# Will this change to a Trainium2 kernel pass its check?

The kernel runs 3 model parts in a row (gemma1b, dsv2, olmo1) on the 8 cores of one Trainium2 chip. It is written with Tile and Bass and kept as a source tree under src/, which a build step joins into one file. The check builds it, runs it in the instruction-level simulator with the race detector on, and compares the outputs with a reference. The source before the change passes.

## The change

~~~diff
--- a/src/gemma1b/keys.py
+++ b/src/gemma1b/keys.py
@@ -20,23 +20,24 @@
             nc.tensor.wait_ge(act.sem, counts[i])
             last = nc.tensor.matmul(b[0][:, :OWN], c.ones[:, :], m.ksq[:, i, :], start=i == 0, stop=i == 1)
         total = pe.up(last)
-        turned = entry.turn_queries(env, s, m)
         for part in range(2):
             for k in range(TILES):
                 last = nc.tensor.matmul(b[2][:, OWN * part : OWN * part + OWN], m.wv[:, k, 128 * part : 128 * part + 128], m.xgo[:, k, :], start=k == 0, stop=k == TILES - 1)
         values = pe.up(last)
+        turned = entry.turn_queries(env, s, m)
         shared = heads.share(nc, s, m.krs[:], b[7][:, :OWN], of_x)
+        root = heads.factor(nc, s, m.krs[:], b[0][:, :OWN], c.eps[:, 1:2], shared, total)
         first = norms.root(nc, s, m.rs[:], b[7][:, :OWN], c.eps[:, 4:5], (dve, shared), scale=1.0 / 1152)
         prod = m.kprod[:].rearrange("p (a b) t -> p a b t", a=2)
         terms = heads.products(nc, s, m.kraw, c.cs1, prod, raws)
-        heads.sums(nc, s, m.kraw, prod, terms)
-        root = heads.factor(nc, s, m.krs[:], b[0][:, :OWN], c.eps[:, 1:2], shared, total)
-        entry.leave_queries(env, s, m, t, 0, turned)
+        summed = heads.sums(nc, s, m.kraw, prod, terms)
+        nc.vector.wait_ge(dve.sem, summed)
         nc.vector.wait_ge(act.sem, root)
         dve.up(nc.vector.tensor_tensor(m.kvo[:, 0:2, :], m.kraw[:], norms.over_tiles(m.krs[:], 2), ALU.mult))
         nc.vector.wait_ge(act.sem, first)
         nc.vector.wait_ge(pe.sem, values)
         got = b[2][:, : 2 * OWN].rearrange("p (n t) -> p n t", n=2)
         s.free(dve, dve.up(nc.vector.tensor_tensor(m.kvo[:, 2:4, :], got, norms.over_tiles(m.rs[:], 2), ALU.mult)), m.kvo)
-        entry.leave_queries(env, s, m, t, 1, turned)
+        for g in range(2):
+            entry.leave_queries(env, s, m, t, g, turned)
 
~~~

## Review

The diff reorders the work in src/gemma1b/keys.py around entry.turn_queries, heads.factor, heads.sums and entry.leave_queries, and adds a wait on dve.sem. What does the whole of keys.py before the change place around these statements, and which banks and tiles does each use?

~~~text
$ cat -n src/gemma1b/keys.py | sed -n '1,60p'
1	from src.common import norms
2	from src.common.consts import ALU, gain
3	from src.gemma1b import entry, heads
4	from src.gemma1b.config import EARLY, OWN, TILES
5	def run(env, m, t):
6	    nc, lanes, c, b = env.nc, env.lanes, env.c, env.banks
7	    uses = [m.xgo, m.sq, m.wk0, m.wk1, m.wv, m.kprod, m.kraw, m.ksq, m.krs, m.rs, m.kvo, c.ones, c.gain, c.eps, c.cs1, *b[:4], b[7]]
8	    with lanes.section("gemma.keys", uses + entry.query_uses(env, m, t)) as s:
9	        pe, act, dve = s.pe, s.act, s.dve
10	        s.warm()
11	        ready = []
12	        for bank, part in ((b[1], 0), (b[3], 1)):
13	            for k in range(TILES):
14	                w = m.wk0[:, k, :] if k < EARLY else m.wk1[:, k - EARLY, :]
15	                last = nc.tensor.matmul(bank[:, :OWN], w[:, 128 * part : 128 * part + 128], m.xgo[:, k, :], start=k == 0, stop=k == TILES - 1)
16	            ready.append(pe.up(last))
17	        counts, raws = heads.leave(nc, s, m.ksq, m.kraw, b[1][:, :OWN], b[3][:, :OWN], gain(c, "gemma1b_g_kn"), ready)
18	        of_x = pe.up(norms.total(nc, c.ones, b[7][:, :OWN], lambda k: m.sq[:, k, :], TILES))
19	        for i in range(2):
20	            nc.tensor.wait_ge(act.sem, counts[i])
21	            last = nc.tensor.matmul(b[0][:, :OWN], c.ones[:, :], m.ksq[:, i, :], start=i == 0, stop=i == 1)
22	        total = pe.up(last)
23	        turned = entry.turn_queries(env, s, m)
24	        for part in range(2):
25	            for k in range(TILES):
26	                last = nc.tensor.matmul(b[2][:, OWN * part : OWN * part + OWN], m.wv[:, k, 128 * part : 128 * part + 128], m.xgo[:, k, :], start=k == 0, stop=k == TILES - 1)
27	        values = pe.up(last)
28	        shared = heads.share(nc, s, m.krs[:], b[7][:, :OWN], of_x)
29	        first = norms.root(nc, s, m.rs[:], b[7][:, :OWN], c.eps[:, 4:5], (dve, shared), scale=1.0 / 1152)
30	        prod = m.kprod[:].rearrange("p (a b) t -> p a b t", a=2)
31	        terms = heads.products(nc, s, m.kraw, c.cs1, prod, raws)
32	        heads.sums(nc, s, m.kraw, prod, terms)
33	        root = heads.factor(nc, s, m.krs[:], b[0][:, :OWN], c.eps[:, 1:2], shared, total)
34	        entry.leave_queries(env, s, m, t, 0, turned)
35	        nc.vector.wait_ge(act.sem, root)
36	        dve.up(nc.vector.tensor_tensor(m.kvo[:, 0:2, :], m.kraw[:], norms.over_tiles(m.krs[:], 2), ALU.mult))
37	        nc.vector.wait_ge(act.sem, first)
38	        nc.vector.wait_ge(pe.sem, values)
39	        got = b[2][:, : 2 * OWN].rearrange("p (n t) -> p n t", n=2)
40	        s.free(dve, dve.up(nc.vector.tensor_tensor(m.kvo[:, 2:4, :], got, norms.over_tiles(m.rs[:], 2), ALU.mult)), m.kvo)
41	        entry.leave_queries(env, s, m, t, 1, turned)
~~~

The diff calls heads.share, heads.factor, heads.products and heads.sums from keys.py. Which engine does each of these functions use, which tiles does it read and write, and what does heads.sums return?

~~~text
$ cat -n src/gemma1b/heads.py | sed -n '1,70p'
1	from src.common.consts import ACT, ALU
2	from src.common.norms import root
3	SHARE = 256 * 1e-6 / 1152
4	def leave(nc, s, sq, raw, lo, hi, gains, ready):
5	    squared, raws = [], []
6	    for i, bank in enumerate((lo, hi)):
7	        nc.scalar.wait_ge(s.pe.sem, ready[i])
8	        squared.append(s.act.up(nc.scalar.activation(sq[:, i, :], bank, ACT.Square)))
9	        raws.append(s.act.up(nc.scalar.activation(raw[:, i, :], bank, ACT.Copy, scale=gains[:, i : i + 1])))
10	    return squared, raws
11	def products(nc, s, raw, cs, prod, counts):
12	    dve, out = s.dve, []
13	    for half, other in ((0, 1), (1, 0)):
14	        nc.vector.wait_ge(s.act.sem, counts[half])
15	        dve.up(nc.vector.tensor_tensor(prod[:, half, half, :], raw[:, half, :], cs[:, 0, :], ALU.mult))
16	        out.append(dve.up(nc.vector.tensor_tensor(prod[:, other, half, :], raw[:, half, :], cs[:, 1, :], ALU.mult)))
17	    return out[1] - 1, out[1]
18	def sums(nc, s, out, prod, counts):
19	    nc.vector.wait_ge(s.dve.sem, counts[1])
20	    s.dve.up(nc.vector.tensor_tensor(out[:, 0, :], prod[:, 0, 0, :], prod[:, 0, 1, :], ALU.subtract))
21	    return s.dve.up(nc.vector.tensor_tensor(out[:, 1, :], prod[:, 1, 1, :], prod[:, 1, 0, :], ALU.add))
22	def share(nc, s, out, of_x, ready):
23	    nc.vector.wait_ge(s.pe.sem, ready)
24	    return s.dve.up(nc.vector.tensor_scalar(out, of_x, SHARE, None, ALU.mult))
25	def factor(nc, s, out, of_head, bias, shared, ready):
26	    nc.vector.wait_ge(s.dve.sem, shared)
27	    nc.vector.wait_ge(s.pe.sem, ready)
28	    both = s.dve.up(nc.vector.tensor_tensor(out, out, of_head, ALU.add))
29	    return root(nc, s, out, out, bias, (s.dve, both))
~~~

The diff moves entry.turn_queries after the value matmuls and both calls of entry.leave_queries to the end. Which engines, banks, tiles and semaphore waits do these two functions use?

~~~text
$ cat -n src/gemma1b/entry.py | sed -n '1,80p'
1	from concourse import bass
2	from src.common import norms
3	from src.common.arena import half
4	from src.common.consts import ALU, EPS
5	from src.gemma1b.config import OWN, ROWS, TILES
6	def own_rows(ins, m, pid):
7	    return m.xo, ins["gemma1b_x"].rearrange("(j c) d -> c j d", c=8)[bass.ds(pid, 1), :, :].rearrange("o j d -> (o j) d"), m.xo[:OWN, :]
8	def query_rows(ins, m, pid):
9	    mine = ins["gemma1b_x"].rearrange("(s g p) d -> s p g d", s=2, p=ROWS)[bass.ds(pid % 2, 1), :, :, :]
10	    return m.xq, mine.rearrange("o p g d -> (o p) g d"), m.xq[:ROWS, :, :]
11	def _turned(nc, s, bank, rows, tokens, ident):
12	    spread = rows.rearrange("t (p k) -> t k p", k=TILES)
13	    for k in range(TILES):
14	        last = nc.tensor.transpose(half(bank)[:, tokens * k : tokens * k + tokens], spread[:, k, :], ident)
15	    return s.pe.up(last), half(bank)[:, : tokens * TILES].rearrange("p (n t) -> p n t", n=TILES)
16	def own(env, m, t):
17	    nc, c, b = env.nc, env.c, env.banks
18	    with env.lanes.section("gemma.own", [m.xo, m.xgo, m.sq, t.norm, t.norm32, c.ident, c.ones, c.eps, b[6]]) as s:
19	        dve = s.dve
20	        nc.vector.memset(c.ones[:], 1.0)
21	        for i, value in enumerate(EPS):
22	            nc.vector.memset(c.eps[:, i : i + 1], value)
23	        full, x = _turned(nc, s, b[6], m.xo[:OWN, :], OWN, c.ident[:OWN, :OWN])
24	        got = dve.up(nc.vector.tensor_scalar(t.norm32[:], t.norm[:], 1.0, None, ALU.add))
25	        nc.vector.wait_ge(dve.sem, got)
26	        nc.vector.wait_ge(s.pe.sem, full)
27	        xg = dve.up(nc.vector.tensor_tensor(m.xgo[:], x, norms.over_tokens(t.norm32[:], OWN), ALU.mult))
28	        nc.scalar.wait_ge(dve.sem, xg)
29	        s.act.up(norms.squares(nc, m.sq[:], x))
30	        s.free(dve, xg, m.xgo, t.norm32)
31	def query_uses(env, m, t):
32	    return [m.xq, m.xgq, m.sqq, t.norm32, env.c.ident, env.banks[4], env.banks[5]]
33	def turn_queries(env, s, m):
34	    return [_turned(env.nc, s, env.banks[4 + g], m.xq[:ROWS, g, :], ROWS, env.c.ident[:ROWS, :ROWS]) for g in range(2)]
35	def leave_queries(env, s, m, t, g, turned):
36	    nc, (full, x) = env.nc, turned[g]
37	    at = slice(ROWS * g, ROWS * g + ROWS)
38	    nc.vector.wait_ge(s.pe.sem, full)
39	    xg = s.dve.up(nc.vector.tensor_tensor(m.xgq[:, :, at], x, norms.over_tokens(t.norm32[:], ROWS), ALU.mult))
40	    nc.scalar.wait_ge(s.dve.sem, xg)
41	    s.act.up(norms.squares(nc, m.sqq[:, :, at], x))
42	    if g:
43	        s.free(s.dve, xg, m.xgq)
44	def residual(env, m):
45	    nc, c, b = env.nc, env.c, env.banks
46	    with env.lanes.section("gemma.residual", [m.xo, m.xt, c.ident, b[7]]) as s:
47	        for k in range(TILES):
48	            last = nc.tensor.transpose(half(b[7])[:, 48 * k : 48 * k + 48], m.xo[:OWN, 128 * k : 128 * k + 128], c.ident[:OWN, :OWN])
49	        own = s.pe.up(last)
50	        nc.vector.wait_ge(s.pe.sem, own)
51	        s.dve.up(nc.vector.tensor_copy(m.xt[:].rearrange("p n t -> p (n t)"), half(b[7])[:, 0:432]))
~~~

In keys.py the old mult of line 36 followed the ACT wait on root, and keys.py lines 32-33 put sums before that factor (defined in heads.py lines 25-29); the diff adds a wait on summed. Open hazards: kraw read after sums, krs in place, bank 7 reads, the PE order of xq and wv, kprod or ksq bytes against xgq and sqq, early frees. Where are these tiles placed?

~~~text
$ grep -rnE 'kprod|kraw|\bksq|sqq|xgq|\bkrs|norm32|\bkvo|\bxq\b' src
src/gemma1b/queries.py:6:    uses = [m.xgq, m.sqq, m.wq, m.qprod, m.qraw, m.qsq, m.qt, m.rq, c.ones, c.gain, c.eps, c.csq, b[6], b[1], b[3]]
src/gemma1b/queries.py:12:                last = nc.tensor.matmul(bank[:, :Q], m.wq[:, k, 128 * part : 128 * part + 128], m.xgq[:, k, :], start=k == 0, stop=k == TILES - 1)
src/gemma1b/queries.py:21:                nc.tensor.matmul(b[3][:ROWS, 2 + g : 3 + g], m.sqq[:, k, rows], c.ones[:, 0:1], start=k == 0, stop=k == TILES - 1)
src/gemma1b/plan.py:18:    "kprod": (A + 6624, [128, 4, 48], F32),
src/gemma1b/plan.py:19:    "ksq": (A + 7392, [128, 2, 48], BF16),
src/gemma1b/plan.py:20:    "krs": (A + 7584, [128, 48], F32),
src/gemma1b/plan.py:21:    "kvo": (A + 7776, [128, 4, 48], BF16),
src/gemma1b/plan.py:24:    "xq": (W + 69312, [128, 2, 1152], BF16),
src/gemma1b/plan.py:25:    "sqq": (W + 73920, [128, 9, 192], BF16),
src/gemma1b/plan.py:26:    "xgq": (A + 20544, [128, 9, 192], BF16),
src/gemma1b/plan.py:39:    "kraw": (A + 27456, [128, 2, 48], F32),
src/gemma1b/entry.py:10:    return m.xq, mine.rearrange("o p g d -> (o p) g d"), m.xq[:ROWS, :, :]
src/gemma1b/entry.py:18:    with env.lanes.section("gemma.own", [m.xo, m.xgo, m.sq, t.norm, t.norm32, c.ident, c.ones, c.eps, b[6]]) as s:
src/gemma1b/entry.py:24:        got = dve.up(nc.vector.tensor_scalar(t.norm32[:], t.norm[:], 1.0, None, ALU.add))
src/gemma1b/entry.py:27:        xg = dve.up(nc.vector.tensor_tensor(m.xgo[:], x, norms.over_tokens(t.norm32[:], OWN), ALU.mult))
src/gemma1b/entry.py:30:        s.free(dve, xg, m.xgo, t.norm32)
src/gemma1b/entry.py:32:    return [m.xq, m.xgq, m.sqq, t.norm32, env.c.ident, env.banks[4], env.banks[5]]
src/gemma1b/entry.py:34:    return [_turned(env.nc, s, env.banks[4 + g], m.xq[:ROWS, g, :], ROWS, env.c.ident[:ROWS, :ROWS]) for g in range(2)]
src/gemma1b/entry.py:39:    xg = s.dve.up(nc.vector.tensor_tensor(m.xgq[:, :, at], x, norms.over_tokens(t.norm32[:], ROWS), ALU.mult))
src/gemma1b/entry.py:41:    s.act.up(norms.squares(nc, m.sqq[:, :, at], x))
src/gemma1b/entry.py:43:        s.free(s.dve, xg, m.xgq)
src/gemma1b/keys.py:7:    uses = [m.xgo, m.sq, m.wk0, m.wk1, m.wv, m.kprod, m.kraw, m.ksq, m.krs, m.rs, m.kvo, c.ones, c.gain, c.eps, c.cs1, *b[:4], b[7]]
src/gemma1b/keys.py:17:        counts, raws = heads.leave(nc, s, m.ksq, m.kraw, b[1][:, :OWN], b[3][:, :OWN], gain(c, "gemma1b_g_kn"), ready)
src/gemma1b/keys.py:21:            last = nc.tensor.matmul(b[0][:, :OWN], c.ones[:, :], m.ksq[:, i, :], start=i == 0, stop=i == 1)
src/gemma1b/keys.py:28:        shared = heads.share(nc, s, m.krs[:], b[7][:, :OWN], of_x)
src/gemma1b/keys.py:30:        prod = m.kprod[:].rearrange("p (a b) t -> p a b t", a=2)
src/gemma1b/keys.py:31:        terms = heads.products(nc, s, m.kraw, c.cs1, prod, raws)
src/gemma1b/keys.py:32:        heads.sums(nc, s, m.kraw, prod, terms)
src/gemma1b/keys.py:33:        root = heads.factor(nc, s, m.krs[:], b[0][:, :OWN], c.eps[:, 1:2], shared, total)
src/gemma1b/keys.py:36:        dve.up(nc.vector.tensor_tensor(m.kvo[:, 0:2, :], m.kraw[:], norms.over_tiles(m.krs[:], 2), ALU.mult))
src/gemma1b/keys.py:40:        s.free(dve, dve.up(nc.vector.tensor_tensor(m.kvo[:, 2:4, :], got, norms.over_tiles(m.rs[:], 2), ALU.mult)), m.kvo)
src/schedule.py:65:        r.gather(0, g.kvo[:])
src/common/setup.py:11:    "norm32": (AT + 11552, [128, 9], F32),
~~~

In keys.py lines 8-9 and 40 and in entry.py lines 42-43 the section supplies pe, act, dve and s.free. In which file are section, up, free and warm defined, so that the effect of the new last instructions can be read?

~~~text
$ grep -rnE 'def (section|up|free|warm|root|total|squares|over_tiles|over_tokens|half)\b' src
src/common/arena.py:21:def half(bank):
src/common/order.py:42:    def up(self, ins):
src/common/order.py:60:    def free(self, line, count, *tensors):
src/common/order.py:67:    def warm(self):
src/common/order.py:91:    def section(self, name, uses):
src/common/norms.py:2:def squares(nc, out, src):
src/common/norms.py:4:def total(nc, ones, bank, sq, tiles):
src/common/norms.py:8:def root(nc, s, out, bank, bias, ready, scale=1.0):
src/common/norms.py:14:def over_tiles(ap, tiles):
src/common/norms.py:16:def over_tokens(ap, tokens):
src/dsv2/queries.py:15:def squares(env, m):
~~~

The grep placed section, up, free and warm in src/common/order.py from line 42 to line 91, and kprod, ksq, krs, kvo, kraw and xgq in plan.py. How do up, free and section count the increments and order the end of a section?

~~~text
$ cat -n src/common/order.py | sed -n '1,80p'
1	ENGINES = {"pe": "tensor", "act": "scalar", "dve": "vector", "pool": "gpsimd"}
2	class Engine:
3	    def __init__(self, engines, line, engine):
4	        self.engines, self.line, self.engine, self.waits = engines, line, engine, []
5	    def wait_ge(self, sem, count):
6	        if self.engines.section:
7	            self.waits.append((sem, count))
8	        else:
9	            self.engine.wait_ge(sem, count)
10	    def flush(self):
11	        for sem, count in self.waits:
12	            self.engine.wait_ge(sem, count)
13	        self.waits = []
14	    def __getattr__(self, name):
15	        op = getattr(self.engine, name)
16	        section = self.engines.section
17	        if not section or not callable(op):
18	            return op
19	        def call(*args, **kwargs):
20	            first, self.waits = self.waits[:1], self.waits[1:]
21	            self.flush()
22	            ins = op(*args, **kwargs)
23	            for sem, count in first:
24	                ins.wait_op(sem, count, "sem-ge")
25	            section.lines[self.line].touch(ins, [*args, *kwargs.values()])
26	            return ins
27	        return call if name not in ("lower_ap", "preload_act_table_set") else op
28	class Engines:
29	    def __init__(self, nc):
30	        self.nc, self.section = nc, None
31	        for line, name in ENGINES.items():
32	            setattr(self, name, Engine(self, line, getattr(nc, name)))
33	    def __getattr__(self, name):
34	        return getattr(self.nc, name)
35	class Line:
36	    def __init__(self, sem):
37	        self.sem, self.n = sem, 0
38	        self.order, self.open, self.last = {}, [], {}
39	    def touch(self, ins, operands):
40	        self.order[ins.ins.name] = at = len(self.order)
41	        self.open += [(at, x.tensor.name) for x in operands if hasattr(x, "tensor")]
42	    def up(self, ins):
43	        ins.then_inc(self.sem, 1)
44	        self.n += 1
45	        at = self.order.get(ins.ins.name, -1)
46	        self.last |= {name: self.n for i, name in self.open if i <= at}
47	        self.open = [(i, name) for i, name in self.open if i > at]
48	        return self.n
49	class Section:
50	    def __init__(self, tc, engines, name, sems, uses):
51	        self.tc, self.engines, self.name, self.uses, self.done = tc, engines, name, list(uses), {}
52	        self.lines = {e: Line(sems[e]) for e in ENGINES}
53	        self.early = set()
54	    def __enter__(self):
55	        self.pe, self.act, self.dve, self.pool = self.lines.values()
56	        self.ctx = self.tc.tile_critical(name=self.name, done=self.done)
57	        self.ctx.__enter__()
58	        self.engines.section = self
59	        return self
60	    def free(self, line, count, *tensors):
61	        self.done.setdefault((line.sem, count), []).extend(t[:] for t in tensors)
62	        self.early |= {id(t) for t in tensors}
63	    def release(self, *tensors):
64	        for line in self.lines.values():
65	            if line.n:
66	                self.free(line, line.n, *tensors)
67	    def warm(self):
68	        self.pool.up(self.tc.nc.gpsimd.nop())
69	    def __exit__(self, *exc):
70	        self.engines.section = None
71	        if exc[0] is None:
72	            for name in ENGINES.values():
73	                getattr(self.engines, name).flush()
74	            for t in self.uses:
75	                if id(t) in self.early:
76	                    continue
77	                name = t[:].tensor.name
78	                users = [line for line in self.lines.values() if name in line.last]
79	                for line in users or [line for line in self.lines.values() if line.n]:
80	                    self.done.setdefault((line.sem, line.last.get(name, line.n)), []).append(t[:])
~~~

The grep placed root and over_tiles in src/common/norms.py. How many instructions does root issue on which engine, and does it order its in-place use of krs, as heads.py line 29 passes out twice?

~~~text
$ cat -n src/common/norms.py | sed -n '1,25p'
1	from src.common.consts import ACT
2	def squares(nc, out, src):
3	    return nc.scalar.activation(out, src, ACT.Square)
4	def total(nc, ones, bank, sq, tiles):
5	    for k in range(tiles):
6	        last = nc.tensor.matmul(bank, ones[:, :], sq(k), start=k == 0, stop=k == tiles - 1)
7	    return last
8	def root(nc, s, out, bank, bias, ready, scale=1.0):
9	    line, count = ready
10	    nc.scalar.wait_ge(line.sem, count)
11	    log = s.act.up(nc.scalar.activation(out, bank, ACT.Ln, bias=bias, scale=scale))
12	    nc.scalar.wait_ge(s.act.sem, log)
13	    return s.act.up(nc.scalar.activation(out, out, ACT.Exp, scale=-0.5))
14	def over_tiles(ap, tiles):
15	    return ap.unsqueeze(1).to_broadcast([ap.shape[0], tiles, ap.shape[1]])
16	def over_tokens(ap, tokens):
17	    return ap.unsqueeze(2).to_broadcast([ap.shape[0], ap.shape[1], tokens])
~~~

The first grep listed plan.py lines 18, 19, 20, 21, 24, 25, 26 and 39 with offsets from A and W. Which other tiles lie on the bytes of kprod, kraw, krs, rs, xgq, sqq and xq?

~~~text
$ cat -n src/gemma1b/plan.py | sed -n '1,60p'
1	from src.common.arena import BF16, CONST, F32, WEIGHT as W, WORK as A
2	TABLE = {
3	    "wk0": (W, [128, 4, 256], BF16),
4	    "wk1": (W + 2048, [128, 5, 256], BF16),
5	    "wv": (W + 4608, [128, 9, 256], BF16),
6	    "wq": (W + 9216, [128, 9, 256], BF16),
7	    "wo": (W + 13824, [128, 2, 1152], BF16),
8	    "gate": (W + 22080, [128, 9, 864], BF16),
9	    "up0": (W + 37632, [128, 4, 864], BF16),
10	    "up1": (W + 44544, [128, 5, 864], BF16),
11	    "down0": (W + 53184, [128, 7, 640], BF16),
12	    "down1": (W + 62144, [128, 7, 512], BF16),
13	    "xo": (A, [128, 1152], BF16),
14	    "xt": (A + 2304, [128, 9, 48], F32),
15	    "sq": (A + 4032, [128, 9, 48], BF16),
16	    "xg": (A + 4896, [128, 9, 48], F32),
17	    "rs": (A + 49600, [128, 48], F32),
18	    "kprod": (A + 6624, [128, 4, 48], F32),
19	    "ksq": (A + 7392, [128, 2, 48], BF16),
20	    "krs": (A + 7584, [128, 48], F32),
21	    "kvo": (A + 7776, [128, 4, 48], BF16),
22	    "kvall": (A + 8160, [128, 8, 4, 48], BF16),
23	    "xgo": (A + 11232, [128, 9, 48], BF16),
24	    "xq": (W + 69312, [128, 2, 1152], BF16),
25	    "sqq": (W + 73920, [128, 9, 192], BF16),
26	    "xgq": (A + 20544, [128, 9, 192], BF16),
27	    "vt": (A + 47008, [128, 2, 384], BF16),
28	    "v": (A + 43168, [128, 3, 256], BF16),
29	    "qprod": (A + 15168, [128, 4, 192], F32),
30	    "qsq": (A + 18240, [128, 2, 192], BF16),
31	    "rq": (A + 19008, [128, 2], F32),
32	    "rs2": (A + 19072, [128, 48], F32),
33	    "pause": (W + 79744, [128, 1024], BF16),
34	    "qt": (A + 19776, [128, 2, 192], BF16),
35	    "sm": (A + 20544, [128, 2, 384], F32),
36	    "p": (A + 23616, [128, 2, 384], BF16),
37	    "inv": (A + 25152, [128, 192], F32),
38	    "qraw": (A + 25920, [128, 2, 192], F32),
39	    "kraw": (A + 27456, [128, 2, 48], F32),
40	    "pt": (A + 28224, [128, 3, 192], BF16),
41	    "st": (A + 29376, [128, 16], F32),
42	    "mix": (A + 29440, [128, 2, 192], BF16),
43	    "yhead0": (A + 15168, [128, 8, 5, 24], BF16),
44	    "yhead1": (A + 17088, [128, 8, 4, 24], BF16),
45	    "ysums0": (A + 49792, [128, 8, 5, 24], BF16),
46	    "ysums1": (A + 51712, [128, 8, 4, 24], BF16),
47	    "t": (A + 30208, [128, 9, 48], F32),
48	    "h20": (A + 31936, [128, 5, 32], BF16),
49	    "h21": (A + 32256, [128, 4, 32], BF16),
50	    "h2c": (A + 32512, [128, 9, 16], BF16),
51	    "x1": (A + 45280, [128, 9, 32], F32),
52	    "x1b": (CONST + 1920, [128, 9, 16], F32),
53	    "hall0": (A + 32800, [128, 8, 5, 32], BF16),
54	    "hall1": (A + 35360, [128, 8, 4, 32], BF16),
55	    "hallc": (A + 37408, [128, 8, 9, 16], BF16),
56	    "act": (A, [128, 3, 256], F32),
57	    "hida": (A + 3072, [128, 7, 256], BF16),
58	    "hidb": (A + 52096, [128, 7, 128], BF16),
59	    "parta0": (A + 6912, [128, 8, 5, 32], BF16),
60	    "parta1": (A + 9472, [128, 8, 4, 32], BF16),
~~~

order.py lines 42-48 count one up per increment and lines 74-80 release each touched tile of uses that was not freed early at the last count of each engine that touched it; root gives two ACT increments with a wait between. Where does tile_critical stand in lib/concourse?

~~~text
$ grep -rnE tile_critical lib/concourse
(library or docs, not printed)
~~~

Line 52 of src/common/order.py takes its sems from a caller below Section, and the earlier grep put section at line 91. Where do the sems come from, and are they used again by another section?

~~~text
$ cat -n src/common/order.py | sed -n '80,125p'
80	                    self.done.setdefault((line.sem, line.last.get(name, line.n)), []).append(t[:])
81	            for line in self.lines.values():
82	                assert not line.open, (self.name, line.open)
83	                if line.n:
84	                    self.done.setdefault((line.sem, line.n), [])
85	        return self.ctx.__exit__(*exc)
86	class Lanes:
87	    RING = 4
88	    def __init__(self, tc, engines):
89	        self.tc, self.engines, self.turn = tc, engines, 0
90	        self.sets = [{e: tc.alloc_semaphore(f"lane_{e}{i}") for e in ENGINES} for i in range(self.RING)]
91	    def section(self, name, uses):
92	        sems = self.sets[self.turn % self.RING]
93	        self.turn += 1
94	        return Section(self.tc, self.engines, name, sems, uses)
~~~

order.py lines 81-94 assert no open operand, put each line's last count into done and hand out four sets in turn. The grep pointed to lib/concourse/tile_rust.pyi line 849. What does that signature say of done?

~~~text
$ cat -n lib/concourse/tile_rust.pyi | sed -n '845,920p'
(library or docs, not printed)
~~~

The first grep over src placed the gather of kvo at src/schedule.py line 65, and xgq now gets its first half after kvo is freed. In what order are keys.run, queries.run, the gather and the neighbouring sections recorded there?

~~~text
$ cat -n src/schedule.py | sed -n '35,90p'
35	from src.dsv2.config import FOLDED, OWN, SPLIT
36	def run(tc, ins, outs, stack):
37	    env = Env(tc, ins, stack)
38	    nc = env.nc
39	    g = env.arena.lay("gemma", g_plan.TABLE)
40	    d = env.arena.lay("dsv2", d_plan.TABLE)
41	    o = env.arena.lay("olmo", o_plan.TABLE)
42	    t = setup.place(nc, env.arena)
43	    with tc.manual_schedule():
44	        gemma_attention(env, g, d, t)
45	        gemma_ffn(env, g, d)
46	        dsv2_attention(env, d, g, o)
47	        dsv2_out(env, d, g, o)
48	        dsv2_ffn(env, d, g, o)
49	        tail(env, g, d, o, outs)
50	def gemma_attention(env, g, d, t):
51	    nc, tc, stream = env.nc, env.tc, env.stream
52	    wk0, wk1, wq, wv, wo = g_layer.attention_loads(env, g)
53	    nc.scalar.preload_act_table_set(LOG_EXP)
54	    pid = nc.sync.partition_id()
55	    for loads in ([wk0], setup.first_gains(env.ins, t), [wk1]):
56	        stream.batch(*loads, queue=nc.scalar)
57	    rows = g_entry.own_rows(env.ins, g, pid), g_entry.query_rows(env.ins, g, pid)
58	    stream.run(([rows[0]], setup.own_angles(env.ins, t, pid), [wv], [rows[1]], [wq], setup.query_angles(env.ins, env.c, t, pid)))
59	    setup.identity(nc, env.lanes, env.c, t)
60	    with Round(tc, [g.kvall[:], g.ysums0[:], g.ysums1[:], g.hall0[:], g.hall1[:], g.hallc[:]]) as r:
61	        g_entry.own(env, g, t)
62	        setup.fill_gains(nc, env.lanes, env.arena, env.c, t)
63	        setup.fill_own(nc, env.lanes, env.arena, env.c, t)
64	        g_keys.run(env, g, t)
65	        r.gather(0, g.kvo[:])
66	        stream.sent(env.lanes)
67	        stream.gate()
68	        lifts = g_layer.lift_loads(env, g)
69	        stream.run(([wo], [lifts[0]], [lifts[1]]))
70	        setup.fill_queries(nc, env.lanes, env.arena, env.c, t)
71	        setup.mask(nc, env.lanes, env.c, t)
72	        g_queries.run(env, g)
73	        g_scores.run(env, g)
74	        g_entry.residual(env, g)
75	        setup.load_rest(nc, env.ins, env.c, t)
76	        g_mix.run(env, g)
77	        r.scatter(1, g.yhead0[:])
78	        r.scatter(2, g.yhead1[:])
79	        stream.sent(env.lanes)
80	        stream.gate()
81	        stream.batch(lifts[2])
82	        g_attn_out.run(env, g)
83	        r.gather(3, g.h20[:])
84	        r.gather(4, g.h21[:])
85	        r.gather(5, g.h2c[:])
86	        stream.sent(env.lanes, [g.pause, g.pause, g.pause])
87	        setup.fill_rest(nc, env.lanes, env.arena, env.c, t)
88	def gemma_ffn(env, g, d):
89	    stream = env.stream
90	    stream.gate()
~~~

src/schedule.py lines 60-72 record own, keys, then the gather of kvo, later queries; they show no section between keys and that gather. Lines 845-920 of the pyi stub show only the signature of tile_critical with done, so entry waits and sem resets stay unread. Does the check accept the changed order?

## Verdict

1. The change puts the query transposes behind the wv matmuls on PE, puts factor before root for m.rs and before products, and puts both leave_queries last.
2. kraw: sums overwrites it from kprod (heads.py 18-21). Before, the mult of keys.py 36 waited on root, whose Ln waited on a DVE add issued after sums. Now factor precedes sums, so that wait no longer covers it; the new DVE wait on summed, the count of the second sum, does.
3. krs: factor waits on shared and total, Ln waits on the add, Exp on Ln (norms.py 8-13), and the mult on root. rs: its Ln stands behind both on ACT; the mult of line 40 waits on first.
4. Cycles: total needs the ACT squares, which need the PE counts in ready. values now precedes the transposes, whose counts leave_queries awaits. The ACT squares of the queries stand last, and DVE awaits none of them.
5. Bytes: xgq spans A+20544 to A+24000; kprod through kvo end at A+8160, kraw starts at A+27456. Banks 4 and 5 are apart from banks 0-3 and 7.
6. Release: up (order.py 42-48) counts increments as they are issued, and free (60-62) takes the count it is given; kvo is freed after both its writes, xgq after its second half.
7. Still open: the entry waits and semaphore reset of tile_critical were not read. They are likely indifferent to order inside the section. The kraw read weighs most, and it is guarded.

Forecast: passes.

## The check

~~~text
tile_stack_gemma1b_dsv2_olmo1.py: 48 modules, 1951 lines
Relative error of output 0 in the simulator: 4.981e-03
Relative error of output 1 in the simulator: 6.575e-03
Relative error of output 2 in the simulator: 7.441e-03
1 passed
~~~

## What the pass rests on

The changed kernel passed, so the order inside the section holds in the check; the run does not show which wait carries it. The new wait on summed is taken away, since factor now runs before sums. Does the race detector then report the read of kraw?

The wait on summed guards the DVE read of m.kraw in the mult for m.kvo[:, 0:2, :] against the DVE writes of m.kraw in heads.sums (heads.py lines 20-21). The wait on root leads through Exp and Ln only to the add in factor, which now stands before sums. Without the wait on summed nothing makes the mult wait until the writes of sums have landed, so the race detector should report a write and a read of kraw on the same engine.

~~~diff
--- a/src/gemma1b/keys.py
+++ b/src/gemma1b/keys.py
@@ -31,7 +31,6 @@
         prod = m.kprod[:].rearrange("p (a b) t -> p a b t", a=2)
         terms = heads.products(nc, s, m.kraw, c.cs1, prod, raws)
         summed = heads.sums(nc, s, m.kraw, prod, terms)
-        nc.vector.wait_ge(dve.sem, summed)
         nc.vector.wait_ge(act.sem, root)
         dve.up(nc.vector.tensor_tensor(m.kvo[:, 0:2, :], m.kraw[:], norms.over_tiles(m.krs[:], 2), ALU.mult))
         nc.vector.wait_ge(act.sem, first)
~~~

Data race: the race detector should raise RaceCondition in the simulator on the kraw tile, between the tensor_tensor of heads.sums (heads.py line 20 or 21) and the mult in keys.py that writes kvo[:, 0:2, :], both on DVE.

~~~text
tile_stack_gemma1b_dsv2_olmo1.py: 48 modules, 1950 lines
E   concourse.bass_interp.WorkerRaceCondition: Worker process crashed during simulation: 1 (exit code 1), 2 (exit code 1), 3 (exit code 1), 4 (exit code 1), 5 (exit code 1), 6 (exit code 1), 7 (exit code 1), 8 (exit code 1)
E   Worker 1 raised bass_rust.RaceCondition: Single-core race (core 0)
E   READ(timed_kernel/gemma_kraw_147) without proper synchronization with prior op WRITE(timed_kernel/gemma_kraw_147) which is DVE instruction #23, but this READ is only synchronized with DVE instructions through #22.
E   Prior Instruction I-483 : DVE TensorTensor wait:S[lane_dve0]>=8 out=[dt.float32@timed_kernel/gemma_kraw_147_set:[[96, 128], [1, 48]]] in=[dt.float32@timed_kernel/gemma_kprod_126_set:[[192, 128], [1, 48]], dt.float32@timed_kernel/gemma_kprod_126_set+48:[[192, 128], [1, 48]]] op=AluOpType.subtract  update:S[lane_dve0]++1 layer=timed_kernel
E   Current Instruction I-485 : DVE TensorTensor wait:S[lane_act0]>=6 out=[dt.bfloat16@timed_kernel/gemma_kvo_129_set:[[192, 128], [1, 96]]] in=[dt.float32@timed_kernel/gemma_kraw_147_set:[[96, 128], [1, 96]], dt.float32@timed_kernel/gemma_krs_128_set:[[48, 128], [0, 2], [1, 48]]] op=AluOpType.mult  update:S[lane_dve0]++1 layer=timed_kernel
E   Prior WRITE AP: PhysicalAccessPattern(ap=[[96, 128], [1, 48]], offset=0, dtype=dt.float32, dynamic_ap_info=None, memref='timed_kernel/gemma_kraw_147', memsetref='timed_kernel/gemma_kraw_147_set', shape_register=None, bass_ap=None)
E   Current READ AP: PhysicalAccessPattern(ap=[[96, 128], [1, 96]], offset=0, dtype=dt.float32, dynamic_ap_info=None, memref='timed_kernel/gemma_kraw_147', memsetref='timed_kernel/gemma_kraw_147_set', shape_register=None, bass_ap=None)
E   Shadow view of prior WRITE:103
E   Shadow view of current READ:179
E   Prior Instruction Traceback:
E     File "test_sim_stack_gemma1b_dsv2_olmo1.py", line 1161, in test_tile_stack_gemma1b_dsv2_olmo1
E       _rtest()
E     File "test_sim_stack_gemma1b_dsv2_olmo1.py", line 867, in test_tile_stack_gemma1b_dsv2_olmo1
E       _ret = tile_stack_gemma1b_dsv2_olmo1_kernel(tc, ins, outs)
E     File "src/main.py:17, in tile_stack_gemma1b_dsv2_olmo1_kernel
E       schedule__run(tc, {name: ap for name, ap in ins.items()}, outs, stack)
E     File "src/schedule.py:44, in schedule__run
E       schedule__gemma_attention(env, g, d, t)
E     File "src/schedule.py:64, in schedule__gemma_attention
E       gemma1b_keys__run(env, g, t)
E     File "src/gemma1b/keys.py:33, in gemma1b_keys__run
E       summed = gemma1b_heads__sums(nc, s, m.kraw, prod, terms)
E     File "src/gemma1b/heads.py:20, in gemma1b_heads__sums
E       s.dve.up(nc.vector.tensor_tensor(out[:, 0, :], prod[:, 0, 0, :], prod[:, 0, 1, :], common_consts__ALU.subtract))
E     File "src/common/order.py:22, in call
E       ins = op(*args, **kwargs)
E   Current Instruction Traceback:
E     File "test_sim_stack_gemma1b_dsv2_olmo1.py", line 1161, in test_tile_stack_gemma1b_dsv2_olmo1
E       _rtest()
E     File "test_sim_stack_gemma1b_dsv2_olmo1.py", line 867, in test_tile_stack_gemma1b_dsv2_olmo1
E       _ret = tile_stack_gemma1b_dsv2_olmo1_kernel(tc, ins, outs)
E     File "src/main.py:17, in tile_stack_gemma1b_dsv2_olmo1_kernel
E       schedule__run(tc, {name: ap for name, ap in ins.items()}, outs, stack)
E     File "src/schedule.py:44, in schedule__run
E       schedule__gemma_attention(env, g, d, t)
E     File "src/schedule.py:64, in schedule__gemma_attention
E       gemma1b_keys__run(env, g, t)
E     File "src/gemma1b/keys.py:35, in gemma1b_keys__run
E       dve.up(nc.vector.tensor_tensor(m.kvo[:, 0:2, :], m.kraw[:], common_norms__over_tiles(m.krs[:], 2), common_consts__ALU.mult))
E     File "src/common/order.py:22, in call
E       ins = op(*args, **kwargs)
E   caused by RuntimeError: in instruction I-485: OpDebugInfo(OpDebugInfoData { op_name: None, tensorizer_id: None, filename: Some("tile_stack_gemma1b_dsv2_olmo1.py"), lineno: Some(86), bass_funcname: Some("common_order__Engine.__getattr__.<locals>.call"), kernel_name: Some("test_tile_stack_gemma1b_dsv2_olmo1:timed_kernel"), 
E   (The other workers' errors are in this exception's `raised`, and on stderr.)
1 failed
~~~

## Why

In src/gemma1b/keys.py the change moves heads.factor ahead of heads.sums, which writes m.kraw on DVE. Before, the Ln behind root waited on factor's DVE add, issued after both sums, so the mult's wait on root also covered kraw. Now that add precedes the sums, and the new wait on dve.sem for summed covers them. The changed kernel passed. With only that wait removed, the simulator raised RaceCondition: the mult's read of kraw was synchronized with DVE through #22, and the write at heads.py line 20 is #23. The runs do not isolate the moved transposes or leave_queries calls.

In these versions the mult's read of kraw held where its waits led, directly or through ACT, to a DVE count no earlier than the second sum's, and failed where they led only to factor's earlier add.

Read before the verdict: src/gemma1b/keys.py:1-60, src/gemma1b/heads.py:1-70, src/gemma1b/entry.py:1-80, src/common/order.py:1-80, src/common/norms.py:1-25, src/gemma1b/plan.py:1-60, src/common/order.py:80-125, lib/concourse/tile_rust.pyi:845-920, src/schedule.py:35-90.
